# Will this change to a Trainium2 kernel pass its check?

The kernel runs 3 model parts in a row (internlm, longf, tinymoe) on the 8 cores of one Trainium2 chip. It is written with Tile and Bass and kept as a source tree under src/, which a build step joins into one file. The check builds it, runs it in the instruction-level simulator with the race detector on, and compares the outputs with a reference. The source before the change passes.

## The change

~~~diff
--- a/src/longf/near.py
+++ b/src/longf/near.py
@@ -73,7 +73,7 @@
     rows.gather(link, plan.near_out_rows[:], plan.near_rows[:])
 def keep_rows(k, plan, which):
     source, op, name = ((plan.near_rows, ALU.mult, "g_m"), (plan.own_out, ALU.add, "b_m"))[which]
-    spread = half_tiles(k, "spread", NEAR_OWN)
+    spread = [k.sums.take("spread", [NEAR_OWN, HALF], F32) for _ in range(2)]
     wide_chain(k, spread, [(k.consts.row(ROW_NORMS + NORMS.index(name), ROWS, NEAR_OWN), plan.rows[:])], True, True)
     for half, bank in zip(HALVES, spread):
         k.nc.vector.tensor_tensor(plan.own_out[:, half], source[:, half], bank[:], op)
--- a/src/score.py
+++ b/src/score.py
@@ -80,15 +80,15 @@
     near_attend(0), mix(4), near_attend(1), near(0), warm(2), near_attend(2), near_attend(3),
     flip_rows(), weigh2(0), mark(2), load_small(), load_lift(0, 1, after=2), load_lift(1, after=2), near_out(4),
     near(1), far_out(3), near(2), far_out(2), near(3), near(4), near(5), near(6),
-    weigh2(1), merge_gains(), flip2(3), project2(3),
-    near(7), near(8), mark_sent(3), load_lower(0, after=3), load_lift(2), flip_heads2(3), far_out(4), far_out(0), near_out(0), load_own(),
+    weigh2(1), far_out(4), merge_gains(), far_out(0),
+    near(7), near_out(0), near(8), mark_sent(3), flip2(3), project2(3), load_lower(0, after=3), load_lift(2), flip_heads2(3), load_own(),
 )
 TINYMOE = (
     flip3(), keep3(), far_out(1), links(1), weigh2(2), lift(0, 0), flip_weights2(0), lift(0, 1), mix2(0), flip_weights2(1), weigh2(3),
     lift(0, 2), mix2(1), flip_weights2(2), lift(0, 3), mix2(2), flip_weights2(3), lift(1, 0), mix2(3), own(0), load_lower(1), load_lift(3),
-    load_lower(2), scales(), send_far(), lift(1, 1), lift(1, 2), factors(), gate(0), lift(1, 3), gate(1), near(9),
-    spread_norm(0), spread_norm(1), near(10), lower(0), lift(2, 0), lift(2, 1), own(1), lift(2, 2), lift(2, 3), own(2), mark_sent(6),
-    load_lift(4, after=6), load_lower(3), load_lower(4), gate(2), lower(1), expert(3), own_lift(0), own_lift(1), own_lift(2),
+    load_lower(2), load_lift(4), scales(), send_far(), near(9), lift(1, 1), lift(1, 2), near(10), factors(), gate(0), lift(1, 3), gate(1),
+    spread_norm(0), spread_norm(1), lower(0), lift(2, 0), lift(2, 1), own(1), lift(2, 2), lift(2, 3), own(2), mark_sent(6),
+    load_lower(3, after=6), load_lower(4), gate(2), lower(1), expert(3), own_lift(0), own_lift(1), own_lift(2),
     own_lower(0), own_lower(1), own(3), own_lower(2), own_lower(3), own(4),
     store_near(1, 2, 3, 4), store_far(), expert(4), lower(4), finish(0), own(5), own(6), finish(1), finish(2),
 )
--- a/src/tinymoe/output.py
+++ b/src/tinymoe/output.py
@@ -19,7 +19,13 @@
     for c, total in enumerate(plan.totals):
         columns = slice(c * BANK_COLUMNS, (c + 1) * BANK_COLUMNS)
         k.nc.tensor.matmul(total[:], lhsT=owners, rhs=plan.parts[:, columns], start=False, stop=True, skip_group_check=True)
-        copy(k.nc, ("act", "dve", "act")[c], mine[:, columns], total[:])
+        if c < len(plan.totals) - 1:
+            copy(k.nc, ("act", "dve")[c], mine[:, columns], total[:])
+            continue
+        half = BANK_COLUMNS // 2
+        for n, engine in enumerate(("act", "dve")):
+            some = slice(n * half, (n + 1) * half)
+            copy(k.nc, engine, mine[:, columns][:, some], total[:, some])
     plan.landed = link.to_first([plan.y_all[:]], [(lambda rank: plan.y_all[rank * OWN : (rank + 1) * OWN, :], mine)])
 def store(k, plan):
     k.nc.sync.dma_start(out=k.outs[2][:, :], in_=plan.y_all[:])
~~~

## Review

No result has been printed yet; the change reorders src/score.py, moves the spread tiles of keep_rows and splits a copy in output.py. This read asks what the unchanged LONGF and TINYMOE hold and what follows them.

~~~text
$ cat -n src/score.py | sed -n '79,130p'
79	LONGF = (
80	    near_attend(0), mix(4), near_attend(1), near(0), warm(2), near_attend(2), near_attend(3),
81	    flip_rows(), weigh2(0), mark(2), load_small(), load_lift(0, 1, after=2), load_lift(1, after=2), near_out(4),
82	    near(1), far_out(3), near(2), far_out(2), near(3), near(4), near(5), near(6),
83	    weigh2(1), merge_gains(), flip2(3), project2(3),
84	    near(7), near(8), mark_sent(3), load_lower(0, after=3), load_lift(2), flip_heads2(3), far_out(4), far_out(0), near_out(0), load_own(),
85	)
86	TINYMOE = (
87	    flip3(), keep3(), far_out(1), links(1), weigh2(2), lift(0, 0), flip_weights2(0), lift(0, 1), mix2(0), flip_weights2(1), weigh2(3),
88	    lift(0, 2), mix2(1), flip_weights2(2), lift(0, 3), mix2(2), flip_weights2(3), lift(1, 0), mix2(3), own(0), load_lower(1), load_lift(3),
89	    load_lower(2), scales(), send_far(), lift(1, 1), lift(1, 2), factors(), gate(0), lift(1, 3), gate(1), near(9),
90	    spread_norm(0), spread_norm(1), near(10), lower(0), lift(2, 0), lift(2, 1), own(1), lift(2, 2), lift(2, 3), own(2), mark_sent(6),
91	    load_lift(4, after=6), load_lower(3), load_lower(4), gate(2), lower(1), expert(3), own_lift(0), own_lift(1), own_lift(2),
92	    own_lower(0), own_lower(1), own(3), own_lower(2), own_lower(3), own(4),
93	    store_near(1, 2, 3, 4), store_far(), expert(4), lower(4), finish(0), own(5), own(6), finish(1), finish(2),
94	)
~~~

The result gave the unchanged LONGF and TINYMOE at lines 79 to 94. This listing asks which files lie in src/, so that the handlers of the moved steps can be found.

~~~text
$ wc -l src/*
    1 src/NAME
  206 src/build.py
   64 src/common/arena.py
   41 src/common/consts.py
   11 src/common/evac.py
   25 src/common/exchange.py
   30 src/common/first.py
   13 src/common/memory.py
   41 src/common/norms.py
   11 src/common/order.py
   15 src/common/pe.py
   29 src/common/program.py
    7 src/common/rows.py
   15 src/common/softmax.py
   23 src/common/stream.py
   11 src/common/types.py
   41 src/internlm/attention.py
   17 src/internlm/config.py
   28 src/internlm/loads.py
   46 src/internlm/output.py
   52 src/internlm/plan.py
   36 src/internlm/qkv.py
   33 src/internlm/tokens.py
   63 src/longf/attention.py
   23 src/longf/config.py
   34 src/longf/loads.py
   79 src/longf/near.py
   85 src/longf/own.py
   19 src/longf/params.py
   62 src/longf/plan.py
   14 src/longf/qkv.py
   11 src/longf/tokens.py
   11 src/main.py
  183 src/schedule.py
   94 src/score.py
   10 src/tinymoe/config.py
   33 src/tinymoe/experts.py
   18 src/tinymoe/loads.py
   25 src/tinymoe/output.py
   37 src/tinymoe/pipeline.py
   43 src/tinymoe/plan.py
   49 src/tinymoe/tokens.py
 1689 total
~~~

The file list names src/schedule.py. This read asks how src/schedule.py ends: the load steps, gate, expert and finish.

~~~text
$ cat -n src/schedule.py | sed -n '160,183p'
160	            ),
161	        )
162	        return {
163	            "load_small": lambda: self.load(loads3.small_loads(k, p)),
164	            "load_lift": lambda x, *which: self.load(loads3.lift_loads(k, p, x, which or (0, 1))),
165	            "load_lower": lambda x: self.load(loads3.lower_loads(k, p, x)),
166	            "merge_gains": lambda: tokens3.merge_gains(k, p, self.two),
167	            "flip3": lambda: tokens3.flip_tokens(k, p, self.two),
168	            "keep3": lambda: tokens3.keep_tokens(k, p, self.two),
169	            "scales": lambda: tokens3.scales(k, p),
170	            "factors": lambda: tokens3.factors(k, p),
171	            "lift": lift,
172	            "gate": gate,
173	            "lower": lower,
174	            "expert": step,
175	            "finish": lambda n: last_steps[n](),
176	        }
177	def run(tc, ins, outs, stack):
178	    with tc.manual_schedule():
179	        s = Schedule(Program(tc, ins, outs, stack))
180	        s.begin()
181	        for steps in (score.INTERNLM, score.CROSSING, score.LONGF, score.TINYMOE):
182	            s.play(steps)
183	        s.links.close()
~~~

The change drops after=6 from load_lift(4) and gives it to load_lower(3); schedule.py lines 164 and 165 pass both steps to self.load. This read asks how src/common/stream.py issues loads, on which engine queue, and what the mark orders.

~~~text
$ cat -n src/common/stream.py | sed -n '1,23p'
1	from dataclasses import dataclass
2	from itertools import cycle, groupby
3	from typing import Any
4	@dataclass(frozen=True)
5	class Load:
6	    tile: Any
7	    out: Any
8	    src: Any
9	    queue: str = "sync"
10	class Stream:
11	    def __init__(self, tc, marks, ring=12, soft=5):
12	        self.tc, self.nc, self.marks, self.count = tc, tc.nc, marks, 0
13	        self.hard = cycle([tc.alloc_semaphore(f"stream_{n}") for n in range(ring)])
14	        self.soft = cycle([tc.alloc_semaphore(f"soft_{n}") for n in range(soft)])
15	    def load(self, loads, mark=None):
16	        for _, group in groupby(loads, key=lambda load: id(load.tile)):
17	            group = [(next(self.soft if load.queue == "gpsimd" else self.hard), load) for load in group]
18	            self.count += 1
19	            with self.tc.tile_critical(name=f"load_{self.count}", done={(sem, 16): [load.tile] for sem, load in group}):
20	                if mark is not None:
21	                    self.marks.hold(getattr(self.nc, group[0][1].queue), mark)
22	                for sem, load in group:
23	                    getattr(self.nc, load.queue).dma_start(out=load.out, in_=load.src).then_inc(sem, 16)
~~~

The load_lift and load_lower steps decide which weight buffers are rewritten. This read asks how src/tinymoe/plan.py places them, the y_all and parts tiles, and with what ring counts.

~~~text
$ cat -n src/tinymoe/plan.py | sed -n '1,43p'
1	from src.common.arena import A, B, C, D
2	from src.common.memory import GATHERED, WORK, WORK_END
3	from src.common.types import BF16, F32, P
4	from src.tinymoe.config import EXPERTS, HIDDEN, HIDDEN_STEPS, SOURCE_WIDTH, STEPS, TOKENS, WIDTH
5	MATRIX = 12_288
6	PLACES = (
7	    (A, "attn1-moe", A + 2 * MATRIX, "attn2-moe"),
8	    (B, "load-moe", B + 2 * MATRIX, "crit2-moe"),
9	    (C + MATRIX, "ffn2-moe", C, "moe"),
10	    (A, "moe2", A + 2 * MATRIX, "moe2"),
11	    (B, "moe2", B + 2 * MATRIX, "moe2"),
12	)
13	class Plan:
14	    def __init__(self, k):
15	        a = k.arena
16	        self.gate, self.up, self.down = [], [], []
17	        for lift, lift_life, lower, lower_life in PLACES:
18	            self.gate.append(a.sbuf("gate", [P, STEPS, HIDDEN], BF16, lift, lift_life))
19	            self.up.append(a.sbuf("up", [P, STEPS, HIDDEN], BF16, lift + MATRIX, lift_life))
20	            self.down.append(a.sbuf("down", [P, HIDDEN_STEPS, WIDTH], BF16, lower, lower_life))
21	        s = k.area(WORK + 2048, WORK_END - 1760)
22	        self.hT = s.take("hT", [P, STEPS, TOKENS], BF16, "moe-moe2")
23	        self.gated = s.ring("gated", [P, HIDDEN_STEPS, TOKENS], F32, 2, "moe-moe2")
24	        self.lifted = s.ring("lifted", [P, HIDDEN_STEPS, TOKENS], F32, 2, "moe-moe2")
25	        self.root = s.take("root3", [P, TOKENS], F32, "moe-moe2")
26	        self.factor = s.take("factor", [P, EXPERTS, TOKENS], F32, "moe-moe2")
27	        source = SOURCE_WIDTH // P
28	        d = k.area(D + 3520, GATHERED)
29	        self.scale = d.take("scale3", [TOKENS, 1], F32, "moe")
30	        self.high = d.take("high", [TOKENS, 1], BF16, "moe")
31	        self.low = d.take("low", [TOKENS, 1], F32, "moe")
32	        self.scales = d.take("scales", [TOKENS, 2, TOKENS], BF16, "moe")
33	        self.yT = d.take("yT", [P, source, TOKENS], BF16, "moe-moe2")
34	        self.squares = d.take("squares", [P, source, TOKENS], BF16, "moe")
35	        self.hidden = k.area(D, D + 1536).ring("hidden3", [P, HIDDEN_STEPS, TOKENS], BF16, 2, "moe-moe2")
36	        s = k.area(WORK_END - 160, WORK_END)
37	        self.gain_raw = s.take("gain3", [P, STEPS // 2, 2], BF16, "attn2-moe2")
38	        self.merged = s.take("merged", [P, 2, STEPS], F32, "attn2-moe2")
39	        self.gates = s.take("gates", [TOKENS, EXPERTS], BF16, "attn2-moe2")
40	        s = k.area(GATHERED + 4096, GATHERED + 12_288)
41	        self.parts = s.take("parts3", [TOKENS, WIDTH], BF16, "ffn2-out")
42	        self.y_all = s.take("y3_all", [TOKENS, WIDTH], BF16, "ffn2-out")
43	        self.part = a.sbuf("part3", [TOKENS, WIDTH], BF16, C, "moe2-out")
~~~

PLACES puts gate[1] and gate[4] both at B, and the change emits load_lift(4) ahead of lift(1, 1), lift(1, 2) and lift(1, 3): a possible overwrite of live bytes or a cycle. This read asks which tiles and queue src/tinymoe/loads.py gives load_lift and load_lower.

~~~text
$ cat -n src/tinymoe/loads.py | sed -n '1,18p'
1	from src.common.stream import Load
2	from src.common.types import P
3	PIECES = 2
4	def small_loads(k, plan):
5	    yield Load(plan.gates, plan.gates[:], k.ins["tinymoe_gates"][:, :])
6	    yield Load(plan.gain_raw, plan.gain_raw[:], k.ins["tinymoe_g_m"][:].rearrange("(s p b) -> p s b", p=P, b=2), "gpsimd")
7	def pieces(tile, out, src):
8	    size = out.shape[1] // PIECES
9	    for c in range(PIECES):
10	        rows = slice(c * size, (c + 1) * size)
11	        yield Load(tile, out[:, rows, :], src[:, rows, :])
12	def lift_loads(k, plan, x, which):
13	    for name, tile in [(("gate", plan.gate[x]), ("up", plan.up[x]))[n] for n in which]:
14	        src = k.ins[f"tinymoe_w_{name}"][x, :, :].rearrange("(s p b) n -> p s (b n)", p=P, b=2)
15	        yield from pieces(tile, tile[:].rearrange("p (s b) n -> p s (b n)", b=2), src)
16	def lower_loads(k, plan, x):
17	    tile = plan.down[x]
18	    yield from pieces(tile, tile[:], k.ins["tinymoe_w_down"][x, :, :].rearrange("(s p) n -> p s n", p=P))
~~~

The same hazard needs the reader's side, since gate[1] and up[1] lie at B and B plus MATRIX. This read asks which weight tile src/tinymoe/experts.py reads in lift and lower for number x.

~~~text
$ cat -n src/tinymoe/experts.py | sed -n '1,33p'
1	from src.common.pe import chain
2	from src.common.types import ALU, F32, FN, P
3	from src.tinymoe.config import BANK_COLUMNS, EXPERTS, HIDDEN_STEPS, STEPS, TOKENS, WIDTH
4	from src.tinymoe.tokens import ORDER
5	def lift_banks(k, count=2):
6	    return [k.lifts.take("lift", [P, HIDDEN_STEPS, TOKENS], F32) for _ in range(count)]
7	def lift_matrix(k, plan, w, bank, steps):
8	    for f in steps:
9	        last = chain(k.nc, bank[:, f, :], [(w[:, s, f * P : (f + 1) * P], plan.hT[:, s, :]) for s in ORDER])
10	    return last
11	def lift(k, plan, x, quarter, sums):
12	    which, half = divmod(quarter, 2)
13	    if half == 0:
14	        sums += lift_banks(k, 1)
15	    lift_matrix(k, plan, (plan.gate, plan.up)[which][x], sums[which], (2 * half, 2 * half + 1))
16	def gate(k, plan, x, sums):
17	    nc = k.nc
18	    gated, lifted, hidden = plan.gated.take(), plan.lifted.take(), plan.hidden.take()
19	    wide = [P, HIDDEN_STEPS, TOKENS]
20	    nc.vector.tensor_tensor(gated[:], sums[0][:], plan.root[:].unsqueeze(1).to_broadcast(wide), ALU.mult)
21	    nc.scalar.activation(gated[:], gated[:], FN.Silu)
22	    nc.vector.tensor_tensor(lifted[:], sums[1][:], plan.factor[:, x, :].unsqueeze(1).to_broadcast(wide), ALU.mult)
23	    nc.vector.tensor_tensor(hidden[:], gated[:], lifted[:], ALU.mult)
24	    return hidden
25	def lower(k, plan, x, hidden, sums):
26	    for c, bank in enumerate(sums):
27	        for f in range(HIDDEN_STEPS):
28	            columns = plan.down[x][:, f, c * BANK_COLUMNS : (c + 1) * BANK_COLUMNS]
29	            first, last = (x, f) == (0, 0), (x, f) == (EXPERTS - 1, HIDDEN_STEPS - 1)
30	            end = k.nc.tensor.matmul(bank[:], lhsT=hidden[:, f, :], rhs=columns, start=first, stop=last, skip_group_check=True)
31	    return end
32	def output_banks(k):
33	    return [k.arena.psum("down3", [TOKENS, BANK_COLUMNS], F32, bank) for bank in (1, 6, 7)][: WIDTH // BANK_COLUMNS]
~~~

lift_loads fills gate[x] and up[x] on the default sync queue; lift reads plan.gate[x] and plan.up[x] for the same x, so experts 1 and 4 share the bytes at B. The library decides what an overlapping offset means. This grep asks where the docs speak of offset tiles, their release and overlap.

~~~text
$ grep -rnE '(overlap|offset=|release)' docs
(library or docs, not printed)
~~~

The last grep pointed to docs/trainium-docs/programming-models/02-tile.md lines 48 to 61; this read asks whether a tile written over an older one that is used again later is allowed.

~~~text
$ cat -n docs/trainium-docs/programming-models/02-tile.md | sed -n '24,84p'
(library or docs, not printed)
~~~

The page's line 48 said that a first write waits for the last use of older tiles on the bytes, which favours a wait on lift(1, 3). A second hazard opens: stream.py line 13 cycles 12 semaphores, so load_lift(4) may share four with load_lift(2), whose readers lift(2, n) now come later. This grep asks what the page says of done in tile_critical.

~~~text
$ grep -rnE '(def tile_critical|tile_critical\(|done=|`done)' docs/trainium-docs/programming-models/02-tile.md
(library or docs, not printed)
~~~

The docs grep pointed to 02-tile.md lines 118 to 160, where sections with done may share a semaphore; this read asks whether a second section on the same semaphore waits for the first one's increments.

~~~text
$ cat -n docs/trainium-docs/programming-models/02-tile.md | sed -n '116,166p'
(library or docs, not printed)
~~~

The page's lines 147 and 157 showed that a listed semaphore counts from the entry and that an increment waits for the previous section's count, so the shared stream semaphores are ordered. The possible cycle of load_lift(4) remains, and schedule.py lines 178 to 182 play the steps under tc.manual_schedule. This grep asks where 02-tile.md says how manual_schedule treats a wait on later work.

~~~text
$ grep -rnE '(SwitchCoreId|manual_schedule|Deadlock detected|tc\.block|Switch arms)' docs/trainium-docs/programming-models/02-tile.md
(library or docs, not printed)
~~~

02-tile.md line 206 wants a written order that can be carried out, and refuses a slot that only later work on the waiting engine itself would free; load_lift(4) on SP likely can wait for lift(1, 3) on PE. Does the changed kernel build, run without a race and match the reference?

## Verdict

1. The change moves far_out, near_out(0), flip2(3), project2(3), near(9), near(10) and load_lift(4), moves mark 6 to load_lower(3), takes spread from k.sums and splits a copy.
2. Weightiest: gate[1]/up[1] and gate[4]/up[4] share B (tinymoe/plan.py 6 to 12), and load_lift(4) now precedes lift(1, 1) to lift(1, 3), which read plan.gate[1] and plan.up[1] (experts.py 15).
3. Tile makes a first write wait for the last use of older tiles on its bytes (02-tile.md 48), so SP waits for PE; line 206 wants an order that can be carried out. The old score already writes load_lower(4) before lower(1) on shared bytes. PE likely needs nothing that SP issues later.
4. load_lift(4) reuses the four stream semaphores of load_lift(2): 4 + 2 + 4 + 2 = 12 between their first loads (stream.py 11 to 17; loads.py 3 to 18). An increment waits for the previous section's count (02-tile.md 157): no semaphore race.
5. Split copies write disjoint columns.
6. Result: likely passes.

Forecast: passes.

## The check

~~~text
tile_stack_internlm_longf_tinymoe.py: 40 modules, 1530 lines
Relative error of output 0 in the simulator: 3.708e-03
Relative error of output 1 in the simulator: 6.815e-03
Relative error of output 2 in the simulator: 7.846e-03
1 passed
~~~

## What the pass rests on

The check passed: outputs 0, 1 and 2 have relative errors 3.708e-03, 6.815e-03 and 7.846e-03. The buffer choice of spread likely carries the early near(9), since lift(0) banks start at 2 and 3. This read asks on which engines scales and factors in src/tinymoe/tokens.py work, to see whether gate(0) depends on PE work after near(9).

~~~text
$ cat -n src/tinymoe/tokens.py | sed -n '26,49p'
26	    for n in range(SOURCE_STEPS):
27	        gain, bias = norm_of(before, "m", n, pairs=True)
28	        scale_and_shift(k.nc, ("dve", "act")[n % 2], plan.yT[:, n, :], plan.banks[n % 2][:, n // 2, :], gain, bias)
29	def scales(k, plan):
30	    nc = k.nc
31	    nc.scalar.activation(plan.squares[:], plan.yT[:], FN.Square)
32	    total = k.sums.take("squares", [TOKENS, 1], F32)
33	    chain(nc, total[:], [(plan.squares[:, n, :], k.consts.one[:]) for n in range(SOURCE_STEPS)])
34	    nc.vector.tensor_scalar(plan.scale[:], total[:], scalar1=1.0 / SOURCE_WIDTH, scalar2=EPS, op0=ALU.mult, op1=ALU.add)
35	    nc.gpsimd.tensor_tensor(plan.scale[:], plan.scale[:], k.consts.half[:TOKENS, :], ALU.pow)
36	    nc.vector.tensor_copy(plan.high[:], plan.scale[:])
37	    nc.vector.tensor_tensor(plan.low[:], plan.scale[:], plan.high[:], ALU.subtract)
38	    for n, part in enumerate((plan.high, plan.low)):
39	        nc.vector.tensor_scalar_mul(plan.scales[:, n, :], k.consts.ident[:TOKENS, :TOKENS], part[:])
40	def factors(k, plan):
41	    nc = k.nc
42	    both = [plan.scales[:, n, :] for n in range(2)]
43	    root = k.sums.take("root", [P, TOKENS], F32)
44	    chain(nc, root[:], [(k.consts.one[:TOKENS, :].to_broadcast([TOKENS, P]), scale) for scale in both])
45	    nc.vector.tensor_copy(plan.root[:], root[:])
46	    factor = k.sums.take("factor", [P, EXPERTS, TOKENS], F32)
47	    for x in range(EXPERTS):
48	        chain(nc, factor[:, x, :], [(plan.gates[:, x : x + 1].to_broadcast([TOKENS, P]), scale) for scale in both])
49	    nc.vector.tensor_copy(plan.factor[:], factor[:])
~~~

The read of tokens.py lines 26 to 49 goes with this one. This grep asks whether the changed near.py holds half_tiles and the new spread line each once or more, so that the search lines of a patch can be exact.

~~~text
$ grep -rnE '(half_tiles|k\.sums\.take\("spread")' src
src/longf/near.py:20:def half_tiles(k, name, count=NEAR):
src/longf/near.py:26:    out = plan.near_out = half_tiles(k, "near_out")
src/longf/near.py:56:    out = plan.near_down = half_tiles(k, "near_down")
src/longf/near.py:69:    plan.near_sums = half_tiles(k, "near_sum", NEAR_OWN)
src/longf/near.py:76:    spread = [k.sums.take("spread", [NEAR_OWN, HALF], F32) for _ in range(2)]
src/longf/own.py:42:    out = k.sums.take("spread", [P, HALF], F32)
~~~

tokens.py lines 44 to 49 showed factors on PE and DVE, and plan.root is what gate(0) reads at experts.py line 20; near.py line 76 holds the new spread line once. Does the kernel stop at the build when spread returns to k.near while near(9) stays ahead of gate(0)?

The safety rests on spread in k.sums, banks 6 and 7. lift(0) takes its first two banks from k.lifts, which begin at 2 and 3, and gate(0) on DVE is their last reader. With spread in k.near, banks 2 and 3, the PE matmul of near(9) waits for gate(0). gate(0) needs plan.root from factors, whose PE matmuls are written after near(9), and stands behind the DVE operation of near(9). This is a cycle, so Tile's scheduler should stop the build with a deadlock on tile slots.

~~~diff
--- a/src/longf/near.py
+++ b/src/longf/near.py
@@ -73,7 +73,7 @@
     rows.gather(link, plan.near_out_rows[:], plan.near_rows[:])
 def keep_rows(k, plan, which):
     source, op, name = ((plan.near_rows, ALU.mult, "g_m"), (plan.own_out, ALU.add, "b_m"))[which]
-    spread = [k.sums.take("spread", [NEAR_OWN, HALF], F32) for _ in range(2)]
+    spread = half_tiles(k, "spread", NEAR_OWN)
     wide_chain(k, spread, [(k.consts.row(ROW_NORMS + NORMS.index(name), ROWS, NEAR_OWN), plan.rows[:])], True, True)
     for half, bank in zip(HALVES, spread):
         k.nc.vector.tensor_tensor(plan.own_out[:, half], source[:, half], bank[:], op)
~~~

Deadlock at the build: Tile's scheduler reports that an instruction of spread or near(9) waits for a tile slot on bank 2 or 3 held by a lift tile, and no simulation runs.

~~~text
tile_stack_internlm_longf_tinymoe.py: 40 modules, 1530 lines
E   concourse.bass_interp.DeadlockException: Deadlock detected!
E   Tile spread_311_3076 (needed by I-3078, InstMatmult from src/common/pe.py:6) is waiting for a slot of tag 'spread_311' (without tag= or offset=, a tile's tag is its name) of pool 'banks' (bufs=1); live tiles on the bytes of that tag's free slots: lift_282_2681.
E   Tile gate_87_199 (needed by I-4612, InstRemoteWaitInc from src/common/stream.py:19) is waiting for a slot of tag 'gate_87' (without tag= or offset=, a tile's tag is its name) of pool 'arena' (bufs=1); live tiles on the bytes of that tag's free slots: gate_78_190.
E   If tiles on the same bytes must be live at the same time, give one of them other bytes, for example with offset= or a larger ring window.
Core 0 deadlocked waiting for tile slot spread_311_3076 (space=PSUM, bytes=262144, tag=Some("spread_311_banks_100")) in I-3078
Core 0 deadlocked waiting for tile slot gate_87_199 (space=SB, bytes=1572864, tag=Some("gate_87_arena_97")) in I-4612
(cores stuck: [0]; every core's waits and its program are in check.log)
1 failed
~~~

## Why

In keep_rows of src/longf/near.py the change takes spread from k.sums, and the check passed. With spread back in half_tiles and the rest of the change kept, Tile's scheduler stopped the build: a matmul needed a slot for spread_311 while lift_282, likely lift(0)'s first bank, was live on its bytes. In the changed src/score.py, near(9) precedes factors() and gate(0). gate(0) reads lift(0)'s banks and plan.root, and factors() computes plan.root from PE matmuls written after those of near(9): a cycle. The runs do not isolate the wait of gate_87 for gate_78, the moved after=6 or the split copy.

In these runs, spread from half_tiles failed with near(9) ahead of gate(0), while spread from k.sums held with near(9) ahead.

Read before the verdict: src/score.py:79-130, src/schedule.py:160-183, src/common/stream.py:1-23, src/tinymoe/plan.py:1-43, src/tinymoe/loads.py:1-18, src/tinymoe/experts.py:1-33, docs/trainium-docs/programming-models/02-tile.md:24-84, docs/trainium-docs/programming-models/02-tile.md:116-166.
